# Will this change to a Trainium2 kernel pass its check?

The kernel runs 3 model parts in a row (fastc, vitl, phimoe) on the 8 cores of one Trainium2 chip. It is written with Tile and Bass and kept as a source tree under src/, which a build step joins into one file. The check builds it, runs it in the instruction-level simulator with the race detector on, and compares the outputs with a reference. The source before the change passes.

## The change

~~~diff
--- a/src/common/exchange.py
+++ b/src/common/exchange.py
@@ -1,5 +1,6 @@
 from contextlib import contextmanager
 from concourse import mybir
+from concourse.replica_groups import get_cc_xor_peer_info
 from src.common.engines import whole
 from src.common.names import EVERYONE
 class Opened:
@@ -10,6 +11,17 @@
             sem = next(self.sems)
             inc = self.cc.remote_dma_broadcast_einops(out, src, remote_sem=sem, sizes=sizes, exact_deps=True, **{kind: pattern})
             self.cc.wait_inc(sem, inc, acquire=[out])
+    def gather(self, m, out, src):
+        sem = next(self.sems)
+        for arm in m.tc.SwitchCoreId([mybir.EngineType.Pool], n=128):
+            chip, rank = arm.logical // 8 * 8, arm.logical % 8
+            peers = [get_cc_xor_peer_info(chip + r, r) for r in range(1, 8)]
+            if rank:
+                to = peers[rank - 1]
+                self.cc.remote_dma(out[:, rank, :], src, remote_sem=sem, pid=to.peer_pid, routing_id=to.peer_routing_id, dma_engine_mask=to.peer_dma_mask)
+            else:
+                self.cc.wait_entry_barrier(synchronizes=[out])
+                self.cc.wait_inc(sem, sum(p.peer_dma_mask.bit_count() for p in peers), acquire=[out])
 @contextmanager
 def opened(m, outs, sends, stream=None):
     with m.tc.collective(replica_groups=EVERYONE, shared_outs=outs, sems=sends, stream=stream) as cc:
--- a/src/common/memory.py
+++ b/src/common/memory.py
@@ -87,6 +87,7 @@
     "ph_tiles16": (211520, "keys", "keys"),
     "ph_rot": (211648, "keys", "pattend"),
     "ph_avg": (14912, "keys", "pattend"),
+    "ph_ones": (15168, "keys", "pattend"),
     "vl_mixT": (22528, "project", "project"),
     "vl_xb": (31744, "project", "leave"),
     "vl_n_stats": (37888, "project", "project"),
@@ -107,8 +108,8 @@
     "ph_xT": (45312, "pattend", "pattend"),
     "ph_c": (45568, "pattend", "pattend"),
     "ph_sq": (46080, "pattend", "pattend"),
-    "ph_var": (46336, "pattend", "pattend"),
-    "ph_root": (46400, "pattend", "pattend"),
+    "ph_diag": (46336, "pattend", "pattend"),
+    "ph_root": (46400, "keys", "pattend"),
     "ph_cn": (46464, "pattend", "pattend"),
     "ph_scaled": (46976, "pattend", "pattend"),
     "ph_hT": (48000, "pattend", "pattend"),
--- a/src/phimoe/attend.py
+++ b/src/phimoe/attend.py
@@ -18,8 +18,7 @@
     s_new = dve.did(nc.vector.tensor_tensor(h.s_new[:, :], ps, h.mask[:, :], ALU.add))
     dve.wait(pe.did(last))
     sT = dve.did(nc.vector.tensor_copy(out=h.sT[:, :, :], in_=by_key.rearrange("p t h b -> p t (h b)")))
-    own.up(32 - own.t)
-    m.act.did(nc.scalar.activation(out=h.stats[:, 7:8], in_=m.const.half[0:64, 0:1], func=ACT.Exp))
+    own.down(2)
     pe.wait(sT)
     for t in range(2):
         last = nc.tensor.transpose(m.arena.bank(6)[0:64, 256 + t * 128 : 384 + t * 128], h.sT[:, t, :], h.ident32[:, :])
@@ -61,16 +60,14 @@
     with section(m, "ph_attend") as done:
         own.begin(done)
         qk, v_new = qkv(m, h, own, rows(m, h, own))
-        own.up(1)
         Pn = softmax(m, h, *scores(m, h, own, qk, v_new))
-        own.down(12)
+        own.down(9)
         made = mix(m, h, own, Pn, v_new)
-        done.at(m.pe.now(), m.const.ident, h.shares, h.avg, h.xT, h.sq, h.hT, h.wq, h.wk, h.wv, h.rot, h.raw, h.qk, h.keys, h.sT, h.ident32,
+        done.at(m.pe.now(), m.const.ident, h.shares, h.avg, h.ones, h.diag, h.xT, h.sq, h.hT, h.wq, h.wk, h.wv, h.rot, h.raw, h.qk, h.keys, h.sT, h.ident32,
                 h.Pn, h.vT, h.v_new, h.PT, h.PT_new, h.values, m.arena.pairs[3])
-        done.at(made, h.xT, h.c, h.sq, h.res, h.var, h.root, h.cn, h.cols.cols, h.scaled, h.hT, h.raw, h.qk, h.sT, h.s_new, h.mask, h.stats,
+        done.at(made, h.xT, h.c, h.sq, h.res, h.root, h.diag, h.ident32, h.cn, h.cols.cols, h.scaled, h.hT, h.raw, h.qk, h.sT, h.s_new, h.mask, h.stats,
                 h.P, h.Pn, h.PT, h.PT_new, h.mix, m.arena.pairs[3])
         done.act = [h.vT, h.v_new, h.P, h.s_new, h.stats, m.const.half, m.arena.pairs[3]]
-        done.pool = [h.var, h.root, m.const.half]
-        own.down(2)
+        done.pool = [h.root, m.const.half]
         own.end()
 
--- a/src/phimoe/leave.py
+++ b/src/phimoe/leave.py
@@ -8,7 +8,7 @@
         own.begin(done)
         for j in range(2):
             nc.tensor.matmul(ps[:, 128 * j : 128 * j + 128], lhsT=h.res[:, j, :], rhs=m.const.ident[:, :], start=j == 0, stop=False)
-        own.down(48 - 32 * own.piece + 16 - own.k)
+        own.down(20)
         by_half = h.mix_all[:, :, :].rearrange("p (v a) (h b) -> p a v h b", a=2, b=OWN)
         for a, (line, copy) in enumerate(((m.dve, nc.vector.tensor_copy), (act, nc.scalar.copy))):
             out = h.mixT[:, :, :].rearrange("p (v h) (a b) -> p a v h b", v=4, a=2)[:, a]
@@ -22,9 +22,10 @@
         act.did(nc.scalar.copy(out=h.y2[:, :], in_=ps))
         done.at(ready, h.res, h.mixT, h.wo, m.const.ident, m.arena.pairs[3])
         done.act = [h.y2, m.arena.pairs[3]]
+        own.down(12)
         own.end()
 def mix_to_all(h):
     return to_all(h.mix_all[:, :, :], h.mix[:, :], "R p f -> S p R f")
-def y2_to_all(h):
-    return to_all(h.y2_all[:, :].rearrange("p (r f) -> p r f", f=256), h.y2[:, :], "R p f -> S p R f")
+def y2_of_all(h):
+    return h.y2_all[:, :].rearrange("p (r f) -> p r f", f=256)
 
--- a/src/phimoe/prepare.py
+++ b/src/phimoe/prepare.py
@@ -7,7 +7,9 @@
         g, r = nc.vector, h.cols.n - 2
         cos, sin = h.cols.cols[:, r : r + 1], h.cols.cols[:, r + 1 : r + 2]
         pool.did(nc.gpsimd.tensor_copy(out=h.ident32[:, :], in_=c.ident[:, :]))
-        pool.did(nc.gpsimd.memset(h.avg[:, :], 1 / 1024))
+        for t, value in ((h.avg, 1 / 1024), (h.root, 1.0)):
+            pool.did(nc.gpsimd.memset(t[:, :], value))
+        dve.did(g.memset(h.ones[:, :], 1.0))
         for j in range(4):
             self.tiles = dve.did(g.tensor_copy(out=h.tiles16[:, j, :], in_=c.ident[0:OWN, 0:OWN]))
         dve.wait(h.cols.turn(m, 5))
@@ -33,6 +35,6 @@
         constants.mask(m, h)
         done.pe = [h.keys, h.cols.rows, h.tiles16, m.const.ident, *m.arena.pairs[0:3]]
         done.act = [h.keys, m.arena.pairs[0], m.arena.pairs[1]]
-        done.dve = [h.cols.cols, h.mask, h.rot, h.tiles16, h.keys, m.const.ident, m.const.minus, m.arena.pairs[1], m.arena.pairs[2]]
-        done.pool = [h.ident32, h.avg, m.const.ident]
+        done.dve = [h.ones, h.cols.cols, h.mask, h.rot, h.tiles16, h.keys, m.const.ident, m.const.minus, m.arena.pairs[1], m.arena.pairs[2]]
+        done.pool = [h.ident32, h.avg, h.root, m.const.ident]
 
--- a/src/phimoe/qkv.py
+++ b/src/phimoe/qkv.py
@@ -1,3 +1,4 @@
+from src.common.names import ACT
 from src.phimoe.config import OWN
 def qkv(m, h, own, ready):
     nc, pe, act, dve = m.nc, m.pe, m.act, m.dve
@@ -9,6 +10,8 @@
         ps = raw_ps[:, j * OWN : (j + 1) * OWN] if j < 5 else v_ps
         for k in range(16):
             t = nc.tensor.matmul(ps, lhsT=w[:, k, c : c + 128], rhs=hT[:, k, :], start=k == 0, stop=k == 15)
+        if j == 3:
+            own.up(2)
         if j > 3:
             ready.append(pe.did(t))
     dve.wait(ready[0])
@@ -23,5 +26,8 @@
     pv = m.arena.bank16(7)[0:OWN, 128:256]
     pe.wait(vT)
     act.wait(pe.did(nc.tensor.transpose(pv, h.vT[:, :], m.const.ident[:, :])))
-    return qk, act.did(nc.scalar.copy(out=h.v_new[:, :], in_=pv))
+    v_new = act.did(nc.scalar.copy(out=h.v_new[:, :], in_=pv))
+    own.up(32 - own.t)
+    act.did(nc.scalar.activation(out=h.stats[:, 7:8], in_=m.const.half[0:64, 0:1], func=ACT.Exp))
+    return qk, v_new
 
--- a/src/phimoe/rows.py
+++ b/src/phimoe/rows.py
@@ -13,28 +13,32 @@
     dve.wait(pe.did(last))
     t = dve.did(nc.vector.tensor_copy(out=h.xT[:, :, :], in_=y1[:, :, m.ds(half * OWN, OWN)]))
     own.up(1)
-    def mean(c, x, tick):
-        out = m.arena.bank(7)[:, c : c + OWN]
-        pe.wait(tick)
-        for k in range(8):
-            last = nc.tensor.matmul(out, lhsT=h.avg[:, :], rhs=x[:, k, :], start=k == 0, stop=k == 7)
-        return out, pe.did(last)
+    mean = m.arena.bank(7)[:, 0:OWN]
+    pe.wait(t)
+    for k in range(8):
+        last = nc.tensor.matmul(mean, lhsT=h.avg[:, :], rhs=h.xT[:, k, :], start=k == 0, stop=k == 7)
+    dve.wait(pe.did(last))
     by_row = lambda x: x.unsqueeze(1).to_broadcast(one)
-    out, t = mean(0, h.xT, t)
-    dve.wait(t)
-    centered = dve.did(nc.vector.tensor_tensor(h.c[:, :, :], h.xT[:, :, :], by_row(out), ALU.subtract))
-    dve.wait(centered)
+    dve.wait(dve.did(nc.vector.tensor_tensor(h.c[:, :, :], h.xT[:, :, :], by_row(mean), ALU.subtract)))
     squares = dve.did(nc.vector.tensor_tensor(h.sq[:, :, :], h.c[:, :, :], h.c[:, :, :], ALU.mult))
     dve.did(nc.vector.tensor_copy(out=h.res[:, :, :], in_=y1[:, m.ds((m.pid_dve & 3) * 2, 2), :]))
     own.up(2)
-    out, t = mean(OWN, h.sq, squares)
-    dve.wait(t)
-    pool.wait(dve.did(nc.vector.tensor_scalar(h.var[:, :], out, EPS, None, ALU.add)))
-    dve.wait(pool.did(nc.gpsimd.tensor_tensor(h.root[:, :], h.var[:, :], m.const.half[:, 0:1].to_broadcast([128, OWN]), ALU.pow)))
-    dve.wait(dve.did(nc.vector.tensor_tensor(h.cn[:, :, :], h.c[:, :, :], by_row(h.root[:, :]), ALU.mult)))
+    var = m.arena.bank(7)[0:OWN, 32:33]
+    pe.wait(squares)
+    for k in range(8):
+        last = nc.tensor.matmul(var, lhsT=h.sq[:, k, :], rhs=h.avg[:, 0:1], start=k == 0, stop=k == 7)
+    dve.wait(pe.did(last))
+    pool.wait(dve.did(nc.vector.tensor_scalar(h.root[0:OWN, 0:1], var, EPS, None, ALU.add)))
+    dve.wait(pool.did(nc.gpsimd.tensor_tensor(h.root[:, 1:2], h.root[:, 0:1], m.const.half[:, 0:1], ALU.pow)))
+    diag = dve.did(nc.vector.tensor_scalar(h.diag[:, :], h.ident32[0:OWN, 0:OWN], h.root[0:OWN, 1:2], None, ALU.mult))
+    own.up(3)
+    roots = m.arena.bank(7)[:, 64 : 64 + OWN]
+    pe.wait(diag)
+    dve.wait(pe.did(nc.tensor.matmul(roots, lhsT=h.ones[:, :], rhs=h.diag[:, :], start=True, stop=True)))
+    dve.wait(dve.did(nc.vector.tensor_tensor(h.cn[:, :, :], h.c[:, :, :], by_row(roots), ALU.mult)))
     gain, bias = (h.cols.cols[:, 16 * j : 16 * j + 16].rearrange("p (c k) -> p c k", c=2).unsqueeze(3).to_broadcast(wide) for j in range(2))
     dve.wait(dve.did(nc.vector.tensor_tensor(h.scaled[:, :, :, :], h.cn[:, :, :].unsqueeze(1).to_broadcast(wide), gain, ALU.mult)))
     t = dve.did(nc.vector.tensor_tensor(h.hT[:, :, :, :], h.scaled[:, :, :, :], bias, ALU.add))
-    own.up(4)
+    own.up(3)
     return t
 
--- a/src/phimoe/state.py
+++ b/src/phimoe/state.py
@@ -25,8 +25,9 @@
         self.xT = at("ph_xT", [128, 8, OWN], BF16)
         self.c = at("ph_c", [128, 8, OWN], F32)
         self.sq = at("ph_sq", [128, 8, OWN], BF16)
-        self.var = at("ph_var", [128, OWN], F32)
-        self.root = at("ph_root", [128, OWN], F32)
+        self.root = at("ph_root", [128, 2], F32)
+        self.diag = at("ph_diag", [OWN, OWN], F32)
+        self.ones = at("ph_ones", [OWN, 128], F32)
         self.cn = at("ph_cn", [128, 8, OWN], F32)
         self.res = at("ph_res", [128, 2, ROWS], BF16)
         self.scaled = at("ph_scaled", [128, 2, 8, OWN], F32)
--- a/src/schedule.py
+++ b/src/schedule.py
@@ -1,4 +1,3 @@
-from src.common.engines import section
 from src.common.exchange import aside, in_written_order, opened
 from src.common.names import BF16
 from src.common.stream import Stream
@@ -11,7 +10,7 @@
 from src.fastc.start import Meanwhile, load_small, start
 from src.fastc.state import Fastc
 from src.phimoe import attend as ph_attend
-from src.phimoe.leave import leave, mix_to_all, y2_to_all
+from src.phimoe.leave import leave, mix_to_all, y2_of_all
 from src.phimoe.prepare import prepare
 from src.phimoe.rows import shares_to_all
 from src.phimoe.state import Phimoe
@@ -20,8 +19,7 @@
 from src.vitl.enter import enter
 from src.vitl.fold import Fold, fold_bias_now
 from src.vitl.last import last_mlp
-from src.vitl.mlp import Own
-from src.vitl.mlp import to_rows as y1_to_rows
+from src.vitl.mlp import Own, rest
 from src.vitl.project import last_to_all, project, turn_bias
 from src.vitl.state import Vitl
 def fastc(m, f, v, h, stream):
@@ -68,30 +66,33 @@
     with opened(m, [h.shares[:, :, :]], 1) as cc:
         last_mlp(m, v, h, own)
         cc.send(shares_to_all(h))
-    stream.start(16, behind=(h.last_got,))
-    stream.start(17, 15, behind=(h.shares,))
+    stream.start(16, 17, 15, behind=(h.shares,))
     return own
 def phimoe(m, v, h, own):
+    store = m.nc.sync.dma_start
+    rows = m.outs[1][:, :].rearrange("(r p) f -> p r f", p=128)
+    def y1_out(i):
+        cols = slice(PIECES[i][0], PIECES[i][0] + PIECES[i][1])
+        store(out=rows[:, 0, cols], in_=v.y1[i][:, :])
+        store(out=rows[:, 1:8, cols], in_=h.y1_all[i][:, 1:8, :])
     with opened(m, [h.mix_all[:, :, :]], 1) as cc:
         ph_attend.attend(m, h, own)
         cc.send(mix_to_all(h))
+    with opened(m, [h.y1_all[0][:, :, :]], 1, "aside") as cc:
+        rest(m, v, own, 32 - own.k)
+        cc.gather(m, h.y1_all[0][:, :, :], v.y1[0][:, :])
     with opened(m, [h.y2_all[:, :]], 1) as cc:
         leave(m, h, own)
-        cc.send(y2_to_all(h))
-    rows = m.outs[1][:, :].rearrange("(r p) f -> p r f", p=128)
-    out = lambda i, first, width: m.nc.sync.dma_start(out=rows[:, :, first : first + width], in_=h.y1_all[i][:, :, :])
-    aside(m, (), y1_to_rows(v, h, 0))
-    aside(m, (), y1_to_rows(v, h, 1))
-    with opened(m, [h.y1_all[2][:, :, :]], 1, "aside") as cc:
-        with section(m, "vl_rest") as done:
-            own.begin(done)
-            own.down(32 - own.k)
-            own.end()
-        cc.send(y1_to_rows(v, h, 2))
-    out(0, *PIECES[0][0:2])
-    m.nc.sync.dma_start(out=m.outs[2][:, :], in_=h.y2_all[:, :])
-    for i in (1, 2):
-        out(i, *PIECES[i][0:2])
+        cc.gather(m, y2_of_all(h), h.y2[:, :])
+    y1_out(0)
+    with opened(m, [h.y1_all[i][:, :, :] for i in (1, 2)], 2, "aside") as cc:
+        cc.gather(m, h.y1_all[1][:, :, :], v.y1[1][:, :])
+        rest(m, v, own, 32)
+        cc.gather(m, h.y1_all[2][:, :, :], v.y1[2][:, :])
+    y1_out(1)
+    store(out=m.outs[2][:, 0:256], in_=h.y2[:, :])
+    store(out=m.outs[2][:, 256:2048], in_=h.y2_all[:, 256:2048])
+    y1_out(2)
 def run(m):
     y0_all = m.nc.dram_tensor("y0_all", [1280, 512], BF16)
     stream = Stream(m)
--- a/src/vitl/mlp.py
+++ b/src/vitl/mlp.py
@@ -1,5 +1,4 @@
-from src.common.engines import Banks
-from src.common.exchange import to_all
+from src.common.engines import Banks, section
 from src.common.names import ACT, ALU
 from src.common.norms import in_turn
 from src.vitl.config import PIECES, SLOPE
@@ -45,6 +44,9 @@
                 made = m.dve.did(nc.vector.scalar_tensor_tensor(y1[:, :], ps, 1 / SLOPE, v.xb[:, first : first + width], ALU.mult, ALU.add))
                 self.use(made, y1, v.xb, pair)
                 self.piece += 1
-def to_rows(v, h, i):
-    return to_all(h.y1_all[i][:, :, :], v.y1[i][:, :], "R p f -> S p R f")
+def rest(m, v, own, n):
+    with section(m, "vl_rest") as done:
+        own.begin(done)
+        own.down(n)
+        own.end()
 
~~~

## Review

The diff starts ph_root at the keys phase, adds ph_ones at offset 15168 and replaces ph_var by ph_diag at 46336. These need the placement table of src/common/memory.py. Which tensors lie around 14912 to 15700 and 46336 to 46976, and between which phases does each one live?

~~~text
$ cat -n src/common/memory.py | sed -n '55,134p'
55	    "fc_u": (35456, "conv", "conv"),
56	    "vl_c_all0": (51200, "conv", "enter"),
57	    "vl_c_all1": (56320, "conv", "enter"),
58	    "vl_rows": (208896, "conv", "ffn2"),
59	    "vl_bv": (209984, "conv", "out"),
60	    "ph_rows": (210496, "conv", "keys"),
61	    "ph_flag": (209440, "conv", "mlp"),
62	    "vl_V": (13952, "ffn2", "vattend"),
63	    "vl_b_o": (25600, "ffn2", "project"),
64	    "fc_y00": (40960, "ffn2", "vattend"),
65	    "vl_qT": (43008, "ffn2", "vattend"),
66	    "vl_kT": (47104, "ffn2", "vattend"),
67	    "vl_cols": (209152, "ffn2", "project"),
68	    "vl_ba16": (209920, "ffn2", "out"),
69	    "vl_bv2": (210240, "ffn2", "enter"),
70	    "fc_cT0": (16064, "out", "enter"),
71	    "fc_cT1": (16704, "out", "enter"),
72	    "fc_y01": (41984, "out", "vattend"),
73	    "vl_bias": (209952, "out", "enter"),
74	    "vl_c": (2048, "enter", "enter"),
75	    "vl_rinv": (209536, "enter", "vattend"),
76	    "vl_up2": (12288, "enter", "enter"),
77	    "vl_b_up": (12544, "enter", "mlp"),
78	    "vl_PT0": (2048, "vattend", "vattend"),
79	    "vl_PT1": (6144, "vattend", "vattend"),
80	    "vl_mix_send": (18432, "vattend", "project"),
81	    "vl_mix_got": (20480, "vattend", "mlp"),
82	    "vl_xr": (24576, "vattend", "project"),
83	    "vl_b_down": (35840, "vattend", "project"),
84	    "ph_cols": (210752, "keys", "pattend"),
85	    "ident32": (210944, "keys", "pattend"),
86	    "ph_mask": (211456, "keys", "pattend"),
87	    "ph_tiles16": (211520, "keys", "keys"),
88	    "ph_rot": (211648, "keys", "pattend"),
89	    "ph_avg": (14912, "keys", "pattend"),
90	    "vl_mixT": (22528, "project", "project"),
91	    "vl_xb": (31744, "project", "leave"),
92	    "vl_n_stats": (37888, "project", "project"),
93	    "vl_n_mv": (37952, "project", "project"),
94	    "vl_n_rstd": (37984, "project", "project"),
95	    "vl_n_xn0": (38016, "project", "project"),
96	    "vl_hT": (40096, "project", "pattend"),
97	    "ph_last_send": (43008, "project", "mlp"),
98	    "ph_last_got": (51200, "project", "mlp"),
99	    "vl_hid0": (2048, "mlp", "leave"),
100	    "vl_hid1": (4096, "mlp", "leave"),
101	    "vl_hid2": (6144, "mlp", "leave"),
102	    "vl_hid3": (8192, "mlp", "leave"),
103	    "ph_last_x": (43520, "mlp", "mlp"),
104	    "ph_last_hid": (44544, "mlp", "mlp"),
105	    "ph_share": (44800, "mlp", "pattend"),
106	    "ph_shares": (55296, "mlp", "pattend"),
107	    "ph_xT": (45312, "pattend", "pattend"),
108	    "ph_c": (45568, "pattend", "pattend"),
109	    "ph_sq": (46080, "pattend", "pattend"),
110	    "ph_var": (46336, "pattend", "pattend"),
111	    "ph_root": (46400, "pattend", "pattend"),
112	    "ph_cn": (46464, "pattend", "pattend"),
113	    "ph_scaled": (46976, "pattend", "pattend"),
114	    "ph_hT": (48000, "pattend", "pattend"),
115	    "ph_res": (48512, "pattend", "leave"),
116	    "ph_raw": (48640, "pattend", "pattend"),
117	    "ph_qk": (48800, "pattend", "pattend"),
118	    "ph_vT": (48960, "pattend", "pattend"),
119	    "ph_v_new": (48992, "pattend", "pattend"),
120	    "ph_sT": (49248, "pattend", "pattend"),
121	    "ph_s_new": (49760, "pattend", "pattend"),
122	    "ph_P": (49824, "pattend", "pattend"),
123	    "ph_Pn": (12288, "pattend", "pattend"),
124	    "ph_PT": (12832, "pattend", "pattend"),
125	    "ph_PT_new": (13088, "pattend", "pattend"),
126	    "ph_stats": (13216, "pattend", "pattend"),
127	    "ph_mix": (13248, "pattend", "leave"),
128	    "ph_mix_all": (59392, "pattend", "leave"),
129	    "vl_y10": (10240, "leave", "leave"),
130	    "vl_y11": (11264, "leave", "leave"),
131	    "vl_y12": (11776, "leave", "leave"),
132	    "ph_mixT": (13376, "leave", "leave"),
133	    "ph_y2": (14400, "leave", "leave"),
134	    "ph_y2_all": (51200, "leave", "leave"),
~~~

The table gives ph_avg 14912, ph_y2 14400 (leave), ph_root 46400 and ph_share 44800; ph_avg lives keys to pattend, so ph_ones at 15168 clears it only if ph_avg takes at most 256 bytes. The diff resizes ph_root and adds ph_diag and ph_ones in src/phimoe/state.py. Which shapes and types are declared around those lines?

~~~text
$ cat -n src/phimoe/state.py | sed -n '1,75p'
1	from src.common.columns import Columns
2	from src.common.names import BF16, F32
3	from src.common.memory import FIXED_AT, RING_AT, SLOT
4	from src.phimoe.config import OWN, ROWS
5	from src.vitl.config import PIECES
6	class Phimoe:
7	    def __init__(self, m, stream):
8	        at, i = m.arena.at, m.ins
9	        self.cols = Columns(m, "ph", [(k, i["phimoe_" + k]) for k in ("g_a", "b_a")], spare=2)
10	        self.ident32 = at("ident32", [128, 128], F32)
11	        self.mask = at("ph_mask", [64, OWN], F32)
12	        self.tiles16 = at("ph_tiles16", [OWN, 4, OWN], BF16)
13	        self.rot = at("ph_rot", [128, 128], BF16)
14	        self.keys, self.values = (m.arena.on("ph_" + n, [128, OWN, 2, 128], BF16, FIXED_AT + b) for n, b in (("keys", 0), ("values", 8192)))
15	        self.flag = at("ph_flag", [128, 1], F32)
16	        self.avg = at("ph_avg", [128, 128], BF16)
17	        self.last_send = at("ph_last_send", [128, 8, ROWS], BF16)
18	        self.last_got = at("ph_last_got", [128, 8, 8 * ROWS], BF16)
19	        self.last_hid = at("ph_last_hid", [128, 4, ROWS], BF16)
20	        self.last_x = at("ph_last_x", [128, 8 * ROWS], F32)
21	        self.share = at("ph_share", [128, 8 * ROWS], BF16)
22	        self.shares = at("ph_shares", [128, 8, 8 * ROWS], BF16)
23	        self.y1_all = [m.arena.on(f"ph_y1_all{i}", [128, 8, width], BF16, RING_AT + 2 * SLOT + 16 * first)
24	                       for i, (first, width, _) in enumerate(PIECES)]
25	        self.xT = at("ph_xT", [128, 8, OWN], BF16)
26	        self.c = at("ph_c", [128, 8, OWN], F32)
27	        self.sq = at("ph_sq", [128, 8, OWN], BF16)
28	        self.var = at("ph_var", [128, OWN], F32)
29	        self.root = at("ph_root", [128, OWN], F32)
30	        self.cn = at("ph_cn", [128, 8, OWN], F32)
31	        self.res = at("ph_res", [128, 2, ROWS], BF16)
32	        self.scaled = at("ph_scaled", [128, 2, 8, OWN], F32)
33	        self.hT = at("ph_hT", [128, 2, 8, OWN], BF16)
34	        self.raw = at("ph_raw", [128, 5, OWN], BF16)
35	        self.qk = at("ph_qk", [128, 5, OWN], BF16)
36	        self.vT = at("ph_vT", [128, OWN], BF16)
37	        self.v_new = at("ph_v_new", [OWN, 128], BF16)
38	        self.sT = at("ph_sT", [128, 2, 64], F32)
39	        self.s_new = at("ph_s_new", [64, OWN], F32)
40	        self.P = at("ph_P", [64, 272], F32)
41	        self.Pn = at("ph_Pn", [64, 272], BF16)
42	        self.PT = at("ph_PT", [128, 2, 64], BF16)
43	        self.PT_new = at("ph_PT_new", [OWN, 64], BF16)
44	        self.stats = at("ph_stats", [64, 8], F32)
45	        self.mix = at("ph_mix", [128, 64], BF16)
46	        self.mix_all = at("ph_mix_all", [128, 8, 64], BF16)
47	        self.mixT = at("ph_mixT", [128, 16, ROWS], BF16)
48	        self.y2 = at("ph_y2", [ROWS, 256], BF16)
49	        self.y2_all = at("ph_y2_all", [ROWS, 2048], BF16)
50	        self.wq = stream.add("ph_wq", 16, 0, i["phimoe_w_q"])
51	        self.wk, self.wv, self.wo = (stream.add("ph_w" + c, 17, b, i["phimoe_w_" + c]) for c, b in (("k", 0), ("v", 4096), ("o", 8192)))
52	    def load(self, m, done):
53	        q, i = m.nc.sync, m.ins
54	        for t, k in ((self.keys, "phimoe_k_past"), (self.values, "phimoe_v_past")):
55	            sem = m.tc.alloc_semaphore("in_" + k)
56	            for b in range(0, OWN, 8):
57	                q.dma_start(out=t[:, b : b + 8, :, :], in_=i[k][b : b + 8, 0, :, :].rearrange("b (t p) e -> p b t e", p=128)).then_inc(sem, 16)
58	            done.more[(sem, 32)] = [t]
59	        table, in_flag = m.nc.inline_tensor(m.np.array([[r == 7] for r in range(8)], dtype="float32"), name="ph_last_core"), m.tc.alloc_semaphore("in_flag")
60	        q.dma_start(out=self.flag[:, :], in_=table[m.ds(m.pid, 1), :].to_broadcast([128, 1])).then_inc(in_flag, 16)
61	        done.more[(in_flag, 16)] = [self.flag]
62	        r = self.cols.n - 2
63	        self.cols.load(m, done, q, [(self.cols.rows[r + j : r + j + 1, c : c + 64], i[k]) for j, k in enumerate(("phimoe_cos", "phimoe_sin")) for c in (0, 64)])
~~~

The shapes settle it: ph_avg is [128, 128] BF16, 256 bytes, ending at 15168; ph_diag and ph_root fit. Lines 23-24 put h.y1_all at RING_AT plus two SLOTs, inside the weight ring, and line 51 keeps wo in piece 17. In the diff the gather of y1_all[0] is written ahead of leave, which reads wo. Which ring slot does piece 17 take?

~~~text
$ cat -n src/common/stream.py | sed -n '1,80p'
1	from src.common.engines import section, whole
2	from src.common.memory import RING, RING_AT, SLOT
3	from src.common.names import BF16
4	def hold(m, tensors):
5	    if tensors:
6	        m.nc.sync.keepalive_nop([m.nc.sync.lower_ap(whole(t)) for t in tensors])
7	class Stream:
8	    def __init__(self, m):
9	        self.m, self.loads = m, {}
10	    def add(self, name, slot, inner, src):
11	        t = self.place(name, slot, inner, src.shape[0] // 128, src.shape[1])
12	        self.load(name, slot, t, [(t[:, :, :], src.rearrange("(k p) n -> p k n", p=128))])
13	        return t
14	    def place(self, name, slot, inner, k, n):
15	        return self.m.arena.on(name, [128, k, n], BF16, RING_AT + (slot % RING) * SLOT + inner)
16	    def load(self, name, slot, tensor, moves):
17	        self.loads.setdefault(slot, []).append((name, tensor, moves))
18	    def start(self, *slots, behind=()):
19	        with section(self.m, "load") as done:
20	            hold(self.m, behind)
21	            self.emit(done, *slots)
22	            next(iter(done.more.values())).extend(behind)
23	    def emit(self, done, *slots):
24	        for s in slots:
25	            for name, tensor, moves in self.loads.pop(s):
26	                sem = self.m.tc.alloc_semaphore("in_" + name)
27	                for out, src in moves:
28	                    self.m.nc.sync.dma_start(out=out, in_=src).then_inc(sem, 16)
29	                done.more[(sem, 16 * len(moves))] = [tensor]
~~~

The slot is the piece number modulo RING, by src/common/stream.py line 15; RING itself was not shown, so the slot of piece 17 stays open. It is imported from src/common/memory.py. What do RING, SLOT, RING_AT and FIXED_AT equal there, and who else lies low, near ph_ones?

~~~text
$ cat -n src/common/memory.py | sed -n '1,54p'
1	STAGES = ("start", "ffn1", "heads", "attend", "conv", "ffn2", "out",
2	          "enter", "vattend", "keys", "project", "mlp",
3	          "pattend", "leave")
4	SLAB = 212_000
5	RING_AT, SLOT, RING = 61_440, 16_384, 8
6	FIXED_AT = RING_AT + RING * SLOT
7	PLAN = {
8	    "ident": (0, "start", "leave"),
9	    "minus": (256, "start", "keys"),
10	    "pick": (512, "start", "project"),
11	    "half": (1856, "start", "pattend"),
12	    "fc_early_rows": (2048, "start", "ffn1"),
13	    "fc_taps_rows": (3072, "start", "ffn1"),
14	    "fc_rows": (2432, "start", "heads"),
15	    "fc_bias_rows": (4096, "start", "ffn2"),
16	    "fc_angles": (9216, "start", "ffn1"),
17	    "fc_mix_got": (16000, "start", "conv"),
18	    "fc_n_stats": (18048, "start", "out"),
19	    "fc_n_mv": (18112, "start", "out"),
20	    "fc_n_rstd": (18144, "start", "out"),
21	    "fc_n_xn0": (18176, "start", "out"),
22	    "fc_n_xn1": (19200, "start", "out"),
23	    "fc_mask": (32704, "start", "conv"),
24	    "fc_xin": (32768, "start", "ffn1"),
25	    "fc_rinv": (60896, "start", "attend"),
26	    "tops": (210976, "start", "vattend"),
27	    "fc_early_cols": (2304, "ffn1", "ffn1"),
28	    "fc_cols": (2688, "ffn1", "ffn2"),
29	    "fc_taps_cols": (3328, "ffn1", "ffn1"),
30	    "fc_trig": (8192, "ffn1", "ffn1"),
31	    "fc_x": (9856, "ffn1", "out"),
32	    "fc_hT": (20224, "ffn1", "ffn2"),
33	    "fc_diag": (21568, "ffn1", "conv"),
34	    "fc_trigT": (30784, "ffn1", "heads"),
35	    "fc_rot": (31424, "ffn1", "heads"),
36	    "fc_hid": (34816, "ffn1", "ffn1", "ffn2", "ffn2"),
37	    "fc_wqk": (40960, "ffn1", "heads"),
38	    "fc_qT": (53760, "ffn1", "attend"),
39	    "fc_kT": (56352, "ffn1", "attend"),
40	    "fc_V": (58912, "ffn1", "attend"),
41	    "fc_raw": (32768, "heads", "heads"),
42	    "fc_straight": (35328, "heads", "heads"),
43	    "fc_turned": (36608, "heads", "heads"),
44	    "fc_qk": (49152, "heads", "attend"),
45	    "fc_v0": (51712, "heads", "attend"),
46	    "fc_v1": (52736, "heads", "attend"),
47	    "fc_mix_send": (13952, "attend", "conv"),
48	    "fc_PT0": (32768, "attend", "attend"),
49	    "fc_PT1": (36224, "attend", "attend"),
50	    "fc_rest": (60256, "attend", "attend"),
51	    "fc_part": (60768, "attend", "attend"),
52	    "fc_bc_g_out": (6144, "conv", "out"),
53	    "fc_bc_b_out": (7168, "conv", "out"),
54	    "fc_gate": (32768, "conv", "conv"),
~~~

RING is 8 and SLOT 16384, so piece 17 takes slot 1 while h.y1_all fills slot 2, shared with pieces congruent to 2; wo is clear of it. The owner of piece 10 stays open. The diff adds Opened.gather, which sends through remote_dma. How do send, opened, aside and in_written_order in src/common/exchange.py order remote writes with the receiver's tile?

~~~text
$ cat -n src/common/exchange.py | sed -n '1,60p'
1	from contextlib import contextmanager
2	from concourse import mybir
3	from src.common.engines import whole
4	from src.common.names import EVERYONE
5	class Opened:
6	    def __init__(self, cc):
7	        self.cc, self.sems = cc, iter(cc.sems)
8	    def send(self, *moves):
9	        for out, src, kind, pattern, sizes in moves:
10	            sem = next(self.sems)
11	            inc = self.cc.remote_dma_broadcast_einops(out, src, remote_sem=sem, sizes=sizes, exact_deps=True, **{kind: pattern})
12	            self.cc.wait_inc(sem, inc, acquire=[out])
13	@contextmanager
14	def opened(m, outs, sends, stream=None):
15	    with m.tc.collective(replica_groups=EVERYONE, shared_outs=outs, sems=sends, stream=stream) as cc:
16	        yield Opened(cc)
17	def aside(m, behind, *moves):
18	    with opened(m, [out for out, *_ in moves], len(moves), "aside") as cc:
19	        if behind:
20	            m.nc.gpsimd.keepalive_nop([m.nc.gpsimd.lower_ap(whole(t)) for t in behind])
21	        cc.send(*moves)
22	def in_written_order(m):
23	    return m.tc.manual_schedule(engines={mybir.EngineType.Pool, mybir.EngineType.SP})
24	def to_all(out, src, pattern, **sizes):
25	    return out, src, "repeat", pattern, sizes or None
26	def swap(out, src, pattern, **sizes):
27	    return out, src, "rearrange", pattern, sizes or None
~~~

These lines show that send pairs a broadcast with a wait that acquires out; the insides of collective are not here. In the diff's gather, rank 0 alone calls wait_entry_barrier, while the other ranks call remote_dma. Where in lib/concourse is wait_entry_barrier defined, and does remote_dma wait for it itself?

~~~text
$ grep -rnE 'entry_barrier|def remote_dma|def wait_inc|def SwitchCoreId|def get_cc_xor_peer_info' lib/concourse
(library or docs, not printed)
~~~

The grep pointed to lib/concourse/tile.py: remote_dma at 1108 takes _entry_barrier_wait_once itself at 1136, so a sender waits too; that method, at 1416, is not yet shown. Lines 23-24 of state.py leave y1_all open against piece 10, and the diff calls own.down before and after the gather. In src/vitl/mlp.py, which weights does own.down read, and when?

~~~text
$ cat -n src/vitl/mlp.py | sed -n '1,55p'
1	from src.common.engines import Banks
2	from src.common.exchange import to_all
3	from src.common.names import ACT, ALU
4	from src.common.norms import in_turn
5	from src.vitl.config import PIECES, SLOPE
6	class Own:
7	    def __init__(self, m, v):
8	        self.m, self.v, self.t, self.piece, self.k = m, v, 0, 0, 0
9	    def begin(self, done):
10	        self.done, self.banks, self.made, self.used = done, Banks(self.m, (0, 1, 2, 3)), {}, {}
11	    def end(self):
12	        for tick, tensor in self.used.values():
13	            self.done.at(tick, tensor)
14	    def use(self, tick, *tensors):
15	        for t in tensors:
16	            self.used[tick[0], id(t)] = tick, t
17	    def up(self, n):
18	        m, v, nc = self.m, self.v, self.m.nc
19	        for t in range(self.t, self.t + n):
20	            b, w = self.banks.take(), v.up[t // 8]
21	            ps = m.arena.bank(b)[:, 0:128]
22	            for i, k in enumerate(in_turn(8)):
23	                last = nc.tensor.matmul(ps, lhsT=w[:, k, t % 8 * 128 : t % 8 * 128 + 128], rhs=v.hT[:, k, :], start=i == 0, stop=i == 7)
24	            ready = m.pe.did(last)
25	            m.act.wait(ready)
26	            self.made[t] = m.act.did(nc.scalar.activation(out=v.hid[t // 8][:, t % 8, :], in_=ps, func=ACT.Silu, scale=SLOPE, bias=v.b_up[:, t : t + 1]))
27	            self.banks.give(b, self.made[t])
28	            self.use(ready, w, v.hT, m.arena.pairs[b // 2])
29	            self.use(self.made[t], v.hid[t // 8], v.b_up, m.arena.pairs[b // 2])
30	        self.t += n
31	    def down(self, n):
32	        m, v, nc = self.m, self.v, self.m.nc
33	        for i in range(n):
34	            (first, width, b), k = PIECES[self.piece], self.k
35	            ps, pair = m.arena.bank(b)[:, 0:width], m.arena.pairs[b // 2]
36	            m.pe.wait(self.made.get(k), None if k else self.banks.free.get(b))
37	            last = nc.tensor.matmul(ps, lhsT=v.hid[k // 8][:, k % 8, :], rhs=v.down[k // 8][:, k % 8, first : first + width], start=k == 0, stop=k == 31)
38	            self.k = (k + 1) % 32
39	            if k % 8 == 7 or i == n - 1:
40	                ready = m.pe.did(last)
41	                self.use(ready, v.hid[k // 8], v.down[k // 8], pair)
42	            if k == 31:
43	                m.dve.wait(ready)
44	                y1 = v.y1[self.piece]
45	                made = m.dve.did(nc.vector.scalar_tensor_tensor(y1[:, :], ps, 1 / SLOPE, v.xb[:, first : first + width], ALU.mult, ALU.add))
46	                self.use(made, y1, v.xb, pair)
47	                self.piece += 1
48	def to_rows(v, h, i):
49	    return to_all(h.y1_all[i][:, :, :], v.y1[i][:, :], "R p f -> S p R f")
~~~

Lines 20 and 37 read v.up[t // 8] and v.down[k // 8], but their slots were not shown, so piece 10 stays open. By lines 33 to 47 the first rest of the diff, 32 - own.k, closes the first piece, then come 20 + 12, then 32, all three pieces. lib/concourse/tile.py line 2572 mentions wait_entry_barrier ahead of a switch. What does the library demand of arms like those in gather?

~~~text
$ cat -n lib/concourse/tile.py | sed -n '2535,2612p'
(library or docs, not printed)
~~~

In gather each arm calls remote_dma or wait_entry_barrier, so none skips the entry barrier. What slots hold v.up and v.down, which y1_all writes meet them, which bank has each piece, and who fills or reads slot 2? A grep of the whole of src for placements and stream calls can show it.

~~~text
$ grep -rnE 'PIECES|stream\.(add|place|start|emit|load)|arena\.on|self\.(up|down)\b|y1_all|RING|behind|def (at|on)\b|own\.(up|down)|Own\(' src
src/vitl/config.py:6:PIECES = ((0, 512, 4), (512, 256, 0), (768, 256, 2))
src/vitl/last.py:10:        own.up(8)
src/vitl/last.py:24:        own.up(1)
src/vitl/last.py:35:        own.up(9)
src/vitl/mlp.py:5:from src.vitl.config import PIECES, SLOPE
src/vitl/mlp.py:34:            (first, width, b), k = PIECES[self.piece], self.k
src/vitl/mlp.py:49:    return to_all(h.y1_all[i][:, :, :], v.y1[i][:, :], "R p f -> S p R f")
src/vitl/state.py:5:from src.common.memory import RING_AT, SLOT
src/vitl/state.py:6:from src.vitl.config import OWN, PIECES
src/vitl/state.py:33:        self.y1 = [at(f"vl_y1{i}", [128, width], BF16) for i, (_, width, _) in enumerate(PIECES)]
src/vitl/state.py:34:        self.raw, self.folded = (stream.place(n, 6, b, k, 384) for n, b, k in (("vl_raw", 0, 8), ("vl_folded", 6144, 4)))
src/vitl/state.py:35:        self.low = m.arena.on("vl_low", [128, 384], F32, RING_AT + 6 * SLOT + 9216)
src/vitl/state.py:36:        stream.load("vl_raw", 6, self.raw, [(self.raw[:, :, 128 * j : 128 * j + 128], i["vitl_w_" + k].rearrange("(k p) n -> p k n", p=128))
src/vitl/state.py:38:        self.wo = stream.add("vl_wo", 7, 0, i["vitl_w_o"])
src/vitl/state.py:40:        self.up, self.down = ([stream.place(f"vl_{n}{j}", s + j, 0, 8, 1024) for j in range(4)] for n, s in (("up", 8), ("down", 12)))
src/vitl/state.py:43:            stream.load(f"vl_up{j}", 8 + j, self.up[j], [(self.up[j][:, :, 512 * a : 512 * a + 512], up[:, :, m.ds(first[a] * 512, 512)]) for a in range(2)])
src/vitl/state.py:44:            stream.load(f"vl_down{j}", 12 + j, self.down[j], [(self.down[j][:, 4 * a : 4 * a + 4, :], down[:, m.ds(first[a] * 4, 4), :]) for a in range(2)])
src/schedule.py:19:from src.vitl.config import PIECES
src/schedule.py:36:    stream.start(4, 5, 6, behind=(f.kT, f.V))
src/schedule.py:41:    stream.start(7, 8, 9, behind=(f.mix_got,))
src/schedule.py:44:        stream.start(10, 11)
src/schedule.py:55:    stream.start(12, 13, behind=v.c_all)
src/schedule.py:57:    stream.start(14)
src/schedule.py:64:    own = Own(m, v)
src/schedule.py:71:    stream.start(16, behind=(h.last_got,))
src/schedule.py:72:    stream.start(17, 15, behind=(h.shares,))
src/schedule.py:82:    out = lambda i, first, width: m.nc.sync.dma_start(out=rows[:, :, first : first + width], in_=h.y1_all[i][:, :, :])
src/schedule.py:85:    with opened(m, [h.y1_all[2][:, :, :]], 1, "aside") as cc:
src/schedule.py:88:            own.down(32 - own.k)
src/schedule.py:91:    out(0, *PIECES[0][0:2])
src/schedule.py:94:        out(i, *PIECES[i][0:2])
src/common/arena.py:1:from src.common.memory import FIXED_AT, PLAN, RING_AT, SLAB, SLOT, verify
src/common/arena.py:10:    def at(self, name, shape, dtype):
src/common/arena.py:16:    def on(self, name, shape, dtype, offset):
src/common/arena.py:17:        assert RING_AT <= offset < FIXED_AT + SLOT
src/common/engines.py:22:    def at(self, tick, *tensors):
src/common/stream.py:2:from src.common.memory import RING, RING_AT, SLOT
src/common/stream.py:15:        return self.m.arena.on(name, [128, k, n], BF16, RING_AT + (slot % RING) * SLOT + inner)
src/common/stream.py:18:    def start(self, *slots, behind=()):
src/common/stream.py:20:            hold(self.m, behind)
(67 lines in all)
~~~

The grep shows v.up[2] at piece 10, so slot 2 holds it before h.y1_all, and up counts 8 + 1 + 9 before attend; the diff finishes the rest there. On ranks other than 0 nothing fills h.y1_all, yet y1_out stores it on each core. In lib/concourse, what judges a read of bytes unwritten or last written as another tensor?

~~~text
$ grep -rnE 'another tensor|[Uu]ninitiali[sz]ed (read|mem|SBUF|PSUM|data)|unwritten|never.written|stale (read|data|bytes)|read.before.writ' lib/concourse
(library or docs, not printed)
~~~

The grep pointed to lib/concourse/bass_interp_rust.pyi line 462, an interpreter setting about reads of bytes unwritten or of another tensor, on by default. What exactly does that setting cover, and does a DMA source count?

~~~text
$ cat -n lib/concourse/bass_interp_rust.pyi | sed -n '430,500p'
(library or docs, not printed)
~~~

Lines 443 and 461 to 463 of that stub say that the tracker keeps the last writer of each byte and that by default a read of unwritten bytes or of another tensor's raises; DMA sources are not singled out there. Whether v.up[2] and h.y1_all count as one tensor depends on the arena. In src/common/arena.py, are at and on views of one slab or separate allocations?

~~~text
$ cat -n src/common/arena.py | sed -n '1,60p'
1	from src.common.memory import FIXED_AT, PLAN, RING_AT, SLAB, SLOT, verify
2	from src.common.names import BF16, F32
3	BANK = 512
4	class Arena:
5	    def __init__(self, nc):
6	        self.nc, self.sizes = nc, {}
7	        self.base = (nc.sbuf_base + 31) // 32 * 32
8	        self.slab = nc.alloc_sbuf_tensor("slab", [128, SLAB // 4], F32)
9	        self.pairs = [nc.alloc_psum_tensor(f"banks{2 * i}{2 * i + 1}", [128, 2, BANK], F32) for i in range(4)]
10	    def at(self, name, shape, dtype):
11	        size = 4 if dtype == F32 else 2
12	        for n in shape[1:]:
13	            size *= n
14	        self.sizes[name] = size
15	        return self.nc.alloc_sbuf_tensor_at(name, shape, dtype, offset=self.base + PLAN[name][0])
16	    def on(self, name, shape, dtype, offset):
17	        assert RING_AT <= offset < FIXED_AT + SLOT
18	        return self.nc.alloc_sbuf_tensor_at(name, shape, dtype, offset=self.base + offset)
19	    def check(self):
20	        assert self.sizes.keys() == PLAN.keys(), self.sizes.keys() ^ PLAN.keys()
21	        verify(self.sizes)
22	    def bank(self, i):
23	        return self.pairs[i // 2][:, i % 2, :]
24	    def bank16(self, i):
25	        return self.bank(i).bitcast(BF16)
~~~

The last lines show that at and on each call alloc_sbuf_tensor_at with a name of its own, so v.up[2] and h.y1_all likely count as separate tensors to the byte tracker. Not shown: how alloc_sbuf_tensor_at registers memory, the amount each remote_dma raises, the section code, and which cores are compared. Does the check stop at the stores of h.y1_all on ranks 1 to 7?

## Verdict

1. The change replaces broadcasts of y1 and y2 by gather: ranks 1 to 7 send to rank 0, and the arm of rank 0 calls wait_inc for the arrivals. Before, each core received the full h.y1_all (to_all, src/vitl/mlp.py 48-49) before storing it.
2. y1_out carries no rank condition: each core stores h.y1_all[i][:, 1:8, :]. On ranks 1 to 7 nothing in the diff writes those bytes.
3. src/phimoe/state.py 23-24 puts h.y1_all in ring slot 2. RING is 8, and src/vitl/state.py 40 puts v.up[2] at piece 10, the same slot. src/common/arena.py 16-18 allocates each under its own name, and bass_interp_rust.pyi 461-463 says that a read of another tensor's bytes raises by default. The store on ranks 1 to 7 therefore likely raises. The h.y2_all store likewise lies at 51200, over ph_last_got.
4. Placement closes: ph_avg ends at 15168, ph_ones at 15680, ph_diag at 46400 and ph_root at 46408, clear of listed tensors of the same phases.
5. Each arm of gather waits for the entry barrier (lib/concourse/tile.py 1136, 1200-1206).
6. Open: the semaphore amount per remote_dma, section waits, and the cores compared. The stale read weighs most.

Forecast: bad read.

## The check

~~~text
tile_stack_fastc_vitl_phimoe.py: 39 modules, 1834 lines
E   concourse.bass_interp.WorkerFailure: Worker process crashed during simulation: 2 (exit code 1), 3 (exit code 1), 5 (exit code 1), 6 (exit code 1), 7 (exit code 1), 8 (exit code 1)
E   Worker 2 raised RuntimeError: Attempt to read data for sbuf tensor timed_kernel/ph_y1_all0_230 (id: 139) accessed memory that's potentially conflicting with
E     - timed_kernel/vl_up2_206 (debug: Some(OpDebugInfo(OpDebugInfoData { op_name: None, tensorizer_id: None, filename: Some("tile_stack_fastc_vitl_phimoe.py"), lineno: Some(174), bass_funcname: Some("common_arena__Arena.on"), kernel_name: Some("test_tile_stack_fastc_vitl_phimoe:timed_kernel"), 
E    [len(self.mem_ids) = 171]
E   caused by RuntimeError: in instruction I-4140: OpDebugInfo(OpDebugInfoData { op_name: None, tensorizer_id: None, filename: Some("tile_stack_fastc_vitl_phimoe.py"), lineno: Some(1795), bass_funcname: Some("schedule__phimoe.<locals>.y1_out"), kernel_name: Some("test_tile_stack_fastc_vitl_phimoe:timed_kernel"), 
E   (The other workers' errors are in this exception's `raised`, and on stderr.)
1 failed
~~~

## Finding the cause

The output names, for worker 2, ph_y1_all0 read over vl_up2 in y1_out, and lists workers 3, 5, 6, 7 and 8 as crashed too, so such a store does stop the run on a rank that receives nothing. A cure could store the gathered rows on rank 0 alone. Where in src are outputs stored, and are partition-id switches already used?

~~~text
$ grep -rnE 'outs\b|Switch|\.pid|logical|core|y2_all|is_root|rank' src
src/main.py:3:EIGHT, HEADS = ("core_a", "core_b", "hbm"), ("core_a", "core_b")
src/main.py:11:def tile_stack_fastc_vitl_phimoe_kernel(tc, ins, outs):
src/main.py:12:    run(Machine(tc, ins, outs))
src/vitl/project.py:14:        dve.did(nc.vector.tensor_copy(out=v.b_up[:, :], in_=v.up2[:, :, :].rearrange("p a t -> p (a t)")[:, m.ds(m.pid_dve * 4, 32)]))
src/vitl/state.py:42:            first = [(m.pid + (2 * j + a)) & 7 for a in range(2)]
src/vitl/state.py:59:        q.dma_start(out=self.xr[:, :], in_=y0_all[m.ds(m.pid * OWN + 256, OWN), :]).then_inc(in_xr, 16)
src/vitl/enter.py:16:    def emit(ps, first, cores, skip, to):
src/vitl/enter.py:18:            rhs = v.c_all[part][:, first : first + cores, :, skip:80]
src/vitl/enter.py:24:                src, dst = ps[j][p, :].rearrange("p (r t) -> p r t", r=cores), to(out[0:64, h, :])
src/schedule.py:60:    m.nc.sync.dma_start(out=m.outs[0][:, :], in_=y0_all[:, :])
src/schedule.py:73:    rows = m.outs[1][:, :].rearrange("(r p) f -> p r f", p=128)
src/schedule.py:84:    with opened(m, [h.y2_all[:, :]], 1) as cc:
src/schedule.py:93:    store(out=m.outs[2][:, 0:256], in_=h.y2[:, :])
src/schedule.py:94:    store(out=m.outs[2][:, 256:2048], in_=h.y2_all[:, 256:2048])
src/common/machine.py:8:    def __init__(self, tc, ins, outs):
src/common/machine.py:9:        self.tc, self.nc, self.outs, self.alu = tc, tc.nc, outs, ALU
src/common/machine.py:14:        self.pid, self.pid_dve = self.nc.sync.partition_id(), self.nc.vector.partition_id()
src/common/memory.py:135:    "ph_y2_all": (51200, "leave", "leave"),
src/common/exchange.py:16:        for arm in m.tc.SwitchCoreId([mybir.EngineType.Pool], n=128):
src/common/exchange.py:17:            chip, rank = arm.logical // 8 * 8, arm.logical % 8
src/common/exchange.py:19:            if rank:
src/common/exchange.py:20:                to = peers[rank - 1]
src/common/exchange.py:21:                self.cc.remote_dma(out[:, rank, :], src, remote_sem=sem, pid=to.peer_pid, routing_id=to.peer_routing_id, dma_engine_mask=to.peer_dma_mask)
src/common/exchange.py:26:def opened(m, outs, sends, stream=None):
src/common/exchange.py:27:    with m.tc.collective(replica_groups=EVERYONE, shared_outs=outs, sems=sends, stream=stream) as cc:
src/phimoe/rows.py:8:    half, wide, one = m.pid_dve & 1, [128, 2, 8, OWN], [128, 8, OWN]
src/phimoe/rows.py:24:    dve.did(nc.vector.tensor_copy(out=h.res[:, :, :], in_=y1[:, m.ds((m.pid_dve & 3) * 2, 2), :]))
src/phimoe/state.py:50:        self.y2_all = at("ph_y2_all", [ROWS, 2048], BF16)
src/phimoe/state.py:60:        table, in_flag = m.nc.inline_tensor(m.np.array([[r == 7] for r in range(8)], dtype="float32"), name="ph_last_core"), m.tc.alloc_semaphore("in_flag")
src/phimoe/state.py:61:        q.dma_start(out=self.flag[:, :], in_=table[m.ds(m.pid, 1), :].to_broadcast([128, 1])).then_inc(in_flag, 16)
src/phimoe/leave.py:30:    return h.y2_all[:, :].rearrange("p (r f) -> p r f", f=256)
src/phimoe/attend.py:6:def scores(m, h, own, qk, v_new):
src/phimoe/attend.py:63:        Pn = softmax(m, h, *scores(m, h, own, qk, v_new))
src/fastc/start.py:9:    q, pid, p = nc.sync, m.pid, nc.scalar.partition_id()
src/fastc/attend.py:30:        by_core = f.kT[:, :].rearrange("p (r t) -> p r t", t=OWN)
src/fastc/attend.py:32:            rest = pool.did(nc.gpsimd.tensor_copy(out=f.rest[:, j, :].rearrange("p (r t) -> p r t", t=16), in_=by_core[:, :, 128 + 16 * j : 144 + 16 * j]))
~~~

Beside the source, docs may state the contract of outputs. The diff delivers the gathered rows to rank 0 alone, which is sound only if the other cores' outputs are not compared. What do the pages under docs say on outputs per core, on the core whose output is compared, and on SwitchCoreId?

~~~text
$ grep -rnE 'SwitchCoreId|core 0|[Ww]orker|compare|outputs? of (each|every|the)|ExternalOutput' docs
(library or docs, not printed)
~~~

The src grep shows gather's own SwitchCoreId as the one switch in src; outs are stored plainly from m.nc.sync. The docs lines did not show whose output is compared, since none speaks of this check. What does check.log print of the test around the run: expected outputs, cores compared, and the stores that failed?

~~~text
$ grep -rnE 'expected|output|compare|run_kernel|num_cores|core_ids?|assert_|_check|def test_|RuntimeError' check.log
17:RuntimeError: in instruction I-4140: OpDebugInfo(OpDebugInfoData { op_name: None, tensorizer_id: None, filename: Some("tile_stack_fastc_vitl_phimoe.py"), lineno: Some(1795), bass_funcname: Some("schedule__phimoe.<locals>.y1_out"), kernel_name: Some("test_tile_stack_fastc_vitl_phimo
33:RuntimeError: Attempt to read data for sbuf tensor timed_kernel/ph_y1_all0_230 (id: 139) accessed memory that's potentially conflicting with
37:RuntimeError: in instruction I-4140: OpDebugInfo(OpDebugInfoData { op_name: None, tensorizer_id: None, filename: Some("tile_stack_fastc_vitl_phimoe.py"), lineno: Some(1795), bass_funcname: Some("schedule__phimoe.<locals>.y1_out"), kernel_name: Some("test_tile_stack_fastc_vitl_phimo
53:RuntimeError: Attempt to read data for sbuf tensor timed_kernel/ph_y1_all0_230 (id: 139) accessed memory that's potentially conflicting with
57:RuntimeError: in instruction I-4140: OpDebugInfo(OpDebugInfoData { op_name: None, tensorizer_id: None, filename: Some("tile_stack_fastc_vitl_phimoe.py"), lineno: Some(1795), bass_funcname: Some("schedule__phimoe.<locals>.y1_out"), kernel_name: Some("test_tile_stack_fastc_vitl_phimo
73:RuntimeError: Attempt to read data for sbuf tensor timed_kernel/ph_y1_all0_230 (id: 139) accessed memory that's potentially conflicting with
77:RuntimeError: in instruction I-4140: OpDebugInfo(OpDebugInfoData { op_name: None, tensorizer_id: None, filename: Some("tile_stack_fastc_vitl_phimoe.py"), lineno: Some(1795), bass_funcname: Some("schedule__phimoe.<locals>.y1_out"), kernel_name: Some("test_tile_stack_fastc_vitl_phimo
93:RuntimeError: Attempt to read data for sbuf tensor timed_kernel/ph_y1_all0_230 (id: 139) accessed memory that's potentially conflicting with
97:RuntimeError: in instruction I-4140: OpDebugInfo(OpDebugInfoData { op_name: None, tensorizer_id: None, filename: Some("tile_stack_fastc_vitl_phimoe.py"), lineno: Some(1795), bass_funcname: Some("schedule__phimoe.<locals>.y1_out"), kernel_name: Some("test_tile_stack_fastc_vitl_phimo
113:RuntimeError: Attempt to read data for sbuf tensor timed_kernel/ph_y1_all0_230 (id: 139) accessed memory that's potentially conflicting with
117:RuntimeError: in instruction I-4140: OpDebugInfo(OpDebugInfoData { op_name: None, tensorizer_id: None, filename: Some("tile_stack_fastc_vitl_phimoe.py"), lineno: Some(1795), bass_funcname: Some("schedule__phimoe.<locals>.y1_out"), kernel_name: Some("test_tile_stack_fastc_vitl_phim
133:RuntimeError: Attempt to read data for sbuf tensor timed_kernel/ph_y1_all0_230 (id: 139) accessed memory that's potentially conflicting with
150:E   Worker 2 raised RuntimeError: Attempt to read data for sbuf tensor timed_kernel/ph_y1_all0_230 (id: 139) accessed memory that's potentially conflicting with
[cut]
~~~

check.log repeats the same read of ph_y1_all0 in y1_out, and its printed lines show nothing of which cores are compared, so that question stays open. Storing on rank 0 alone could use a switch on the queue of m.nc.sync. In lib/concourse/tile.py, where an earlier grep pointed to SwitchCoreId at line 2623, may a switch run on SP with arms left empty?

~~~text
$ cat -n lib/concourse/tile.py | sed -n '2608,2686p'
(library or docs, not printed)
~~~

SwitchCoreId takes a list of engines and the docstring at 2623-2660 of lib/concourse/tile.py does not forbid SP or empty arms. Still open is which cores' outputs are compared. Does lib/concourse hold the test wrapper named timed_kernel, or a rule on the output core?

~~~text
$ grep -rnE 'timed_kernel|tile_stack_fastc|output_core|outputs? (of|from) (core|worker|rank) ?0|only (core|rank|worker) 0|(core|rank|worker) 0('"'"'s)? output' lib/concourse
(nothing)
~~~

lib/concourse printed nothing on the test wrapper or on which core is compared, so that stays unknown; gather itself delivers to rank 0 alone. A switch on SP around the stores of gathered rows would remove the reads on other ranks. Do kernels in lib/concourse/kernels run SwitchCoreId on SP, with arms that emit nothing?

~~~text
$ grep -rnE 'SwitchCoreId\(|EngineType\.SP\]|arm\.logical|manual_schedule\(' lib/concourse/kernels
(library or docs, not printed)
~~~

The printed lines that name a switch engine name Pool; none of those lines shows SP or an empty arm, so both stay likely but unseen. Rank 0's store would follow the wait_inc of gather's Pool arm inside a second switch. In lib/concourse/tile.py, where a grep pointed to wait_inc at line 727, what does its docstring say of switches?

~~~text
$ cat -n lib/concourse/tile.py | sed -n '727,806p'
(library or docs, not printed)
~~~

The docstring of wait_inc says that the arms of a SwitchCoreId need not announce equal totals for one slot: what depends on the arrivals is held, within an arm, for the count of that very arm, and past the join for the greatest of the arms' counts, up to which the join pads the others. Reading gathered tiles in later rank 0 arms thus likely stays ordered. Whether SP accepts a switch and which cores are compared were not shown. Does the check pass once rank 0 alone stores what was gathered?

The message names, for worker 2, y1_out reading ph_y1_all0 over bytes last written as vl_up2; six workers are listed, worker 1 (rank 0) not among them. src/phimoe/state.py lines 23-24 place h.y1_all in ring slot 2; src/vitl/state.py line 40 places v.up[2] at piece 10, the same slot by src/common/stream.py line 15. The change replaced the broadcast by Opened.gather, whose sends go to rank 0 alone (src/common/exchange.py lines 19 to 21), yet y1_out stores h.y1_all[i][:, 1:8, :] on each core. On ranks 1 to 7 nothing had arrived, so the read finds the weights. The store of h.y2_all at line 94 of src/schedule.py has the same fault and likely would raise next. The patch keeps the gathers and moves the stores of gathered data into the arms of rank 0.

~~~diff
--- a/src/common/exchange.py
+++ b/src/common/exchange.py
@@ -31,6 +31,10 @@
         if behind:
             m.nc.gpsimd.keepalive_nop([m.nc.gpsimd.lower_ap(whole(t)) for t in behind])
         cc.send(*moves)
+def at_root(m):
+    for arm in m.tc.SwitchCoreId([mybir.EngineType.SP], n=128):
+        if arm.logical % 8 == 0:
+            yield
 def in_written_order(m):
     return m.tc.manual_schedule(engines={mybir.EngineType.Pool, mybir.EngineType.SP})
 def to_all(out, src, pattern, **sizes):
--- a/src/schedule.py
+++ b/src/schedule.py
@@ -1,4 +1,4 @@
-from src.common.exchange import aside, in_written_order, opened
+from src.common.exchange import aside, at_root, in_written_order, opened
 from src.common.names import BF16
 from src.common.stream import Stream
 from src.fastc import attend as fc_attend
@@ -74,7 +74,8 @@
     def y1_out(i):
         cols = slice(PIECES[i][0], PIECES[i][0] + PIECES[i][1])
         store(out=rows[:, 0, cols], in_=v.y1[i][:, :])
-        store(out=rows[:, 1:8, cols], in_=h.y1_all[i][:, 1:8, :])
+        for _ in at_root(m):
+            store(out=rows[:, 1:8, cols], in_=h.y1_all[i][:, 1:8, :])
     with opened(m, [h.mix_all[:, :, :]], 1) as cc:
         ph_attend.attend(m, h, own)
         cc.send(mix_to_all(h))
@@ -91,7 +92,8 @@
         cc.gather(m, h.y1_all[2][:, :, :], v.y1[2][:, :])
     y1_out(1)
     store(out=m.outs[2][:, 0:256], in_=h.y2[:, :])
-    store(out=m.outs[2][:, 256:2048], in_=h.y2_all[:, 256:2048])
+    for _ in at_root(m):
+        store(out=m.outs[2][:, 256:2048], in_=h.y2_all[:, 256:2048])
     y1_out(2)
 def run(m):
     y0_all = m.nc.dram_tensor("y0_all", [1280, 512], BF16)
~~~

The check likely passes: ranks 1 to 7 no longer read h.y1_all or h.y2_all, and rank 0 reads bytes that arrived through those tensors. The risks left are that the build refuses a switch on SP, or that the outputs of other ranks are compared and found incomplete.

~~~text
tile_stack_fastc_vitl_phimoe.py: 39 modules, 1840 lines
Relative error of output 0 in the simulator: 3.694e-03
Relative error of output 1 in the simulator: 4.542e-03
Relative error of output 2 in the simulator: 5.673e-03
1 passed
~~~

The fix was run again with one part left out at a time (lines of the changed kernel):
- src/common/exchange.py:34: needed; without it: 
- src/schedule.py:1: needed; without it: E   NameError: name 'at_root' is not defined
- src/schedule.py:77: needed; without it: E   concourse.bass_interp.WorkerFailure: Worker process crashed during simulation: 2 (exit code 1), 3 (exit code 1), 4 (exit code 1), 5 (exit code 1), 6 (exit code 1), 7 (exit code 1), 8 (exit code 1)
- src/schedule.py:94: needed; without it: E   concourse.bass_interp.WorkerFailure: Worker process crashed during simulation: 2 (exit code 1), 6 (exit code 1), 7 (exit code 1), 8 (exit code 1)

## Why

Opened.gather in src/common/exchange.py sends to rank 0 alone, but y1_out in src/schedule.py stored h.y1_all[i][:, 1:8, :] on each core. h.y1_all lies in ring slot 2, which v.up[2] had filled as piece 10. The failing run names worker 2 reading ph_y1_all0 in y1_out over vl_up2. With the stores of h.y1_all and h.y2_all placed in rank 0's arms, the check passed. With either store left outside those arms, workers crashed again, worker 1 not listed; those two runs print no tensor, so the same kind of read is only likely there.

In these runs, storing from h.y1_all held where each storing core had received the stored part, by broadcast before the change and by gather on rank 0 after the fix, and failed where cores that had received nothing into it stored it.

Read before the verdict: src/common/memory.py:55-134, src/phimoe/state.py:1-75, src/common/stream.py:1-80, src/common/memory.py:1-54, src/common/exchange.py:1-60, src/vitl/mlp.py:1-55, lib/concourse/tile.py:2535-2612, lib/concourse/bass_interp_rust.pyi:430-500, src/common/arena.py:1-60.
